# Will this change to a Trainium2 kernel pass its check?

The kernel runs 3 model parts in a row (starcoder3, gmlpb, pe) on the 8 cores of one Trainium2 chip. It is written with Tile and Bass and kept as a source tree under src/, which a build step joins into one file. The check builds it, runs it in the instruction-level simulator with the race detector on, and compares the outputs with a reference. The source before the change passes.

## The change

~~~diff
--- a/src/common/collect.py
+++ b/src/common/collect.py
@@ -3,7 +3,7 @@
 def shifted(k, count, shift, rows):
     return k.mem["wide"][0:count, 128 - shift : 128 - shift + rows]
 def add_parts(k, bank, received, rows, extra, between=lambda i: None):
-    psum = k.bank(bank)[0:rows, 0 : received[0].shape[-1]]
+    psum = k.bank(bank)[0:rows, :]
     pairs = [(picker(k, t, rows), part) for t, part in enumerate(received)] + extra
     for i, (w, m) in enumerate(pairs):
         between(i)
--- a/src/common/parts.py
+++ b/src/common/parts.py
@@ -10,7 +10,7 @@
         k = self.k
         bank = self.banks.take(k.PE)
         each = ready if isinstance(ready, list) else [ready] + [None] * len(pairs)
-        psum = k.bank(bank)[0 : out.shape[0], 0 : out.shape[1]]
+        psum = k.bank(bank)[0 : out.shape[0], :]
         for i, (w, m) in enumerate(pairs):
             k.PE.wait(each[i])
             product = k.pe.matmul(psum, w, m, start=i == 0, stop=i == len(pairs) - 1)
--- a/src/common/weave.py
+++ b/src/common/weave.py
@@ -1,5 +1,4 @@
 from src.common.order import section
-from src.common.setup import idle
 def weave(k, att, steps, heads, mixed_out, pieces, act_turns=lambda i: i % 3 == 2):
     mixed, n = {}, len(steps)
     for i in range(n + 2):
@@ -24,14 +23,12 @@
                 mixed[u] = att.out_credit[before.bank] = k.ACT.mark(k.act.copy(out, psum))
         yield i
     return mixed
-def run(k, name, att, banks, iterations, it, mix, before=None, after=None, spare=0):
+def run(k, name, att, banks, iterations, it, mix, before=None, after=None):
     with section(k, name):
         if before:
             before()
         for _ in range(iterations):
             next(it)
-        if spare:
-            idle(k, spare, banks)
         att.over(mix)
         banks.over(k)
         if after:
--- a/src/gmlpb/layer.py
+++ b/src/gmlpb/layer.py
@@ -64,6 +64,5 @@
         pe_layer.early_loads(k, "tables", "gm_zr01")
         rows.collect(k, 0, "gm_x")
         block(k, 1, lambda: k.mem["gm_x"][:], meet, lambda: k.rest.send(meet, range(2)))
-        pe_layer.early_loads(k, "repeated", "gm_zr11")
-    low.write()
+    return low
 
--- a/src/pe/attend.py
+++ b/src/pe/attend.py
@@ -8,7 +8,6 @@
 from src.pe.config import COLS, DIM, HEADS, P, TILES, TOKENS
 from src.pe.owned import scale
 OUT = BANKS["mixed"]
-EXTRA = 7
 def query_tile(k, t, head):
     m, dims, bank = k.mem, slice(DIM * head, DIM * head + DIM), OUT
     return Tile(
@@ -34,8 +33,8 @@
         if i == 2:
             scaled.append(scale(k, 0))
         t, one = divmod(i - HEADS - 2, HEADS)
-        if i >= EXTRA and extra:
-            others = [lambda mixed, one=extra.pop(0): one(banks)]
+        if extra and i >= 7:
+            others = [lambda mixed, work=extra.pop(0): work(banks)]
         else:
             others = [lambda mixed: idle(k, (5, 4, 3, 3, 2)[min(i, 4)], banks)]
         return ([lambda mixed: project(t, one, mixed)] if 0 <= t < TILES else []) + others
@@ -48,6 +47,12 @@
             for piece in pieces(i):
                 piece(mixed)
         yield
-    run_woven(k, "pe_att", att, banks, HEADS * TILES + 3, everything(), "pe_mix")
+    def early():
+        for name in weights.buffers:
+            k.ACT.mark(k.act.copy(m[name][:, 0:1], m["minus_half"][:, 0:1]))
+            k.DVE.mark(k.dve.tensor_copy(m[name][:, 1:2], m["minus_half"][:, 0:1]))
+        k.ACT.wait_own()
+        k.DVE.wait_own()
+    run_woven(k, "pe_att", att, banks, HEADS * TILES + 3, everything(), "pe_mix", early)
     assert COLS == HEADS and TOKENS == P * TILES
 
--- a/src/pe/config.py
+++ b/src/pe/config.py
@@ -7,5 +7,4 @@
 SCALE = 0.125
 UP_BLOCKS = HIDDEN // CORES // P
 COLS = WIDTH // 512
-QUARTER = WIDTH // 4
 
--- a/src/pe/layer.py
+++ b/src/pe/layer.py
@@ -6,7 +6,7 @@
 from src.common.setup import idle, table, warm
 from src.gmlpb import rows
 from src.pe import attend, enter, loads, mlp, owned, qkv
-from src.pe.config import COLS, QUARTER, TILES, WIDTH
+from src.pe.config import COLS, TILES
 def early_loads(k, name, behind):
     repeated = [("pe_scales", ("ls_a", "ls_m")), ("pe_bias", ("b_o", "b_down"))]
     what = {
@@ -25,17 +25,16 @@
 def gather(k, meet, name):
     for half in range(2):
         meet.gather_turned(k.mem[f"{name}{half}"][:], k.mem[f"{name}_own{half}"])
-def run(k):
+def run(k, before):
     m = k.mem
     y1 = Output(k, "y1", lambda t: m["gm_y"][16 * t : 16 * t + 16, :], 512, k.outs[1][:, :], range(4))
-    quarters = [m[f"pe_out{q}"] for q in range(WIDTH // QUARTER)]
-    y2 = LastOutput(k, quarters, lambda t, cols: m[f"pe_y{cols.start // QUARTER}"][16 * t : 16 * t + 16, :], k.outs[2], range(TILES))
+    halves = [m[f"pe_out{j}"] for j in range(COLS)]
+    y2 = LastOutput(k, halves, lambda t, cols: m[f"pe_y{cols.start // 512}"][16 * t : 16 * t + 16, :], k.outs[2], range(TILES))
     recv = [m[f"pe_recv{t}{j}"][:] for t in range(TILES) for j in range(COLS)]
     high = [k.rest.output(range(2))] + [k.rest.output(range(t, t + 1)) for t in range(2, 5)]
-    roots = [one.all[:] for one in (y1, *high)] + [one[:] for one in quarters]
+    roots = [one.all[:] for one in (y1, *high)] + [half[:] for half in halves]
     outs = [m[f"pe_h{i}"][:] for i in range(2)] + recv + [m[f"pe_h2{i}"][:] for i in range(2)] + roots
-    outs += [m[f"pe_mlp_recv{t}{q}"][:] for q in range(len(quarters)) for t in range(TILES)]
-    n = len(outs) - (TILES - 1) * len(quarters) + 2
+    n = len(outs) + len(recv) + 2
     rows.collect(k, 1, "gm_y")
     with meeting(k, outs + k.rest.buffers(range(2, 5)), n=n, phases=2, roots=len(roots)) as meet:
         k.rest.fill("pe_norm")
@@ -48,7 +47,8 @@
         k.rest.fill("pe_h")
         late_loads(k)
         k.rest.sums(5)
-        y1.write()
+        for one in (*before, y1):
+            one.write()
         qkv.run(k)
         table(k, ACT.Exp)
         k.rest.send(meet, range(4, 5))
@@ -63,7 +63,7 @@
         with section(k, "pe_mid"):
             sums, turns, spare = Ring([0, 1]), Ring([2, 3]), Ring([4])
             owned.collect_attention(k, sums)
-            idle(k, 8, spare)
+            idle(k, 12, spare)
             owned.norm(k, turns)
             sums.over(k)
             turns.over(k)
@@ -76,7 +76,7 @@
         for one in high[2:]:
             one.send(meet)
         owned.base(k, 1, lambda cols: m["pe_x4"][:, cols])
-        warm(k, 18, "pe_h2")
+        warm(k, 21, "pe_h2")
         for one in high[1:]:
             one.write()
         with section(k, "pe_mlp"):
@@ -85,13 +85,11 @@
             mlp.down(k, parts, ready)
             banks.over(k)
             parts.banks.over(k)
-        for q in range(len(quarters)):
-            meet.scatter_rows(*((m[f"pe_mlp_recv{t}{q}"][:], m[f"pe_mlp_part{t}{q}"][:]) for t in range(TILES)))
+        send_parts(k, meet, [(t, j) for j in range(COLS) for t in range(TILES)])
         warm(k, 6, "end")
-        for q in range(len(quarters)):
-            with section(k, f"pe_end{q}"):
-                received = [f"pe_mlp_recv{t}{q}" for t in range(TILES)]
-                k.over(owned.collect_piece(k, received, QUARTER * q, m[f"pe_y{q}"][:], Ring([q])), f"pe_y{q}")
-            y2.send(meet, q)
-            y2.write(q)
+        for j in range(COLS):
+            with section(k, f"pe_end{j}"):
+                k.over(owned.collect_piece(k, j, m[f"pe_y{j}"][:], Ring([j])), f"pe_y{j}")
+            y2.send(meet, j)
+            y2.write(j)
 
--- a/src/pe/mlp.py
+++ b/src/pe/mlp.py
@@ -1,6 +1,6 @@
 from src.common.kern import ACT
 from src.common.rows import by_tile, natural
-from src.pe.config import HALF, KT, P, QUARTER, TILES, TOKENS, UP_BLOCKS, WIDTH
+from src.pe.config import COLS, HALF, KT, P, TILES, TOKENS, UP_BLOCKS
 def up(k, banks):
     m, points, used = k.mem, [], [banks.take(k.PE) for _ in range(UP_BLOCKS)]
     for half in range(2):
@@ -19,9 +19,9 @@
     return points
 def down(k, parts, ready):
     m = k.mem
-    for q in range(WIDTH // QUARTER):
+    for j in range(COLS):
         for t in range(TILES):
-            name, cols = f"pe_mlp_part{t}{q}", slice(QUARTER * q, QUARTER * (q + 1))
+            cols = slice(512 * j, 512 * j + 512)
             pairs = [(m["pe_hid"][:, b, P * t : P * t + P], m["pe_wdown"][:, b, cols]) for b in range(UP_BLOCKS)]
-            parts.group(name, m[name][:], pairs, ready)
+            parts.group(f"pe_part{t}{j}", m[f"pe_part{t}{j}"][:], pairs, ready)
 
--- a/src/pe/owned.py
+++ b/src/pe/owned.py
@@ -18,18 +18,17 @@
     for b in range(w.shape[1]):
         point = k.DVE.mark(k.dve.tensor_tensor(w[:, b, :], w[:, b, :], k.mem["pe_scales"][:, which, :], OP.mult))
     return point
-def collect_piece(k, received, first, out, banks):
-    m, bank, parts = k.mem, banks.take(k.PE), [k.mem[name][:] for name in received]
-    psum, summed = add_parts(k, bank, parts, ROWS, [])
+def collect_piece(k, j, out, banks):
+    m, bank, cols = k.mem, banks.take(k.PE), slice(512 * j, 512 * j + 512)
+    psum, summed = add_parts(k, bank, [m[f"pe_recv{t}{j}"][:] for t in range(TILES)], ROWS, [])
     k.DVE.wait(summed)
-    cols = slice(first, first + parts[0].shape[-1])
     point = k.DVE.mark(k.dve.tensor_tensor(out, psum, m["pe_x4"][:, cols], OP.add))
     banks.free(point)
     return point
 def collect_attention(k, banks):
     for j in range(COLS):
         x4, stats = k.mem["pe_x4"][:, 512 * j : 512 * j + 512], k.mem["small"][0:ROWS, 12 + 6 * j : 18 + 6 * j]
-        collect_piece(k, [f"pe_recv{t}{j}" for t in range(TILES)], 512 * j, x4, banks)
+        collect_piece(k, j, x4, banks)
         k.DVE.wait_own()
         k.DVE.mark(k.dve.bn_stats(stats, x4))
 def norm(k, turns):
--- a/src/pe/plan.py
+++ b/src/pe/plan.py
@@ -1,5 +1,5 @@
 from src.common.kern import BF16, F32
-from src.pe.config import COLS, HALF, KT, QUARTER, ROWS, TILES, TOKENS, UP_BLOCKS, WIDTH
+from src.pe.config import COLS, HALF, KT, ROWS, TILES, TOKENS, UP_BLOCKS, WIDTH
 from src.starcoder3.plan import RA, RB, RC, RD, RE, RF, SLOT
 def place(k, places):
     at, s = k.mem.place, places["att"]
@@ -32,16 +32,13 @@
     at("pe_mix", [128, TOKENS], BF16, places["mix"], ("pe_att", "pe_att"))
     for t in range(TILES):
         for j in range(COLS):
-            at(f"pe_part{t}{j}", [128, 512], BF16, RA + 12800 + 2048 * t + 1024 * j, ("pe_att", "pe_mid"))
-            at(f"pe_recv{t}{j}", [128, 512], BF16, RA + 18944 + 2048 * t + 1024 * j, ("pe_in", "pe_mid"))
+            at(f"pe_part{t}{j}", [128, 512], BF16, RA + 12800 + 2048 * t + 1024 * j, ("pe_att", "pe_mlp"))
+            at(f"pe_recv{t}{j}", [128, 512], BF16, RA + 18944 + 2048 * t + 1024 * j, ("pe_in", "pe_mlp"))
     at("pe_x4", [ROWS, WIDTH], F32, RA + 25088, ("pe_in", "pe_mlp"))
     at("pe_n2", [ROWS, WIDTH], BF16, RD + 29696, ("pe_mid", "pe_mid"))
     at("pe_hid", [128, UP_BLOCKS, TOKENS], BF16, places["mix"] + 768, ("pe_mlp", "pe_mlp"))
-    for q in range(WIDTH // QUARTER):
-        at(f"pe_y{q}", [ROWS, QUARTER], BF16, RD + 31744 + 512 * q, ("pe_mlp", "end"))
-        at(f"pe_out{q}", [128, TILES, QUARTER], BF16, RB + SLOT + 1536 * q, ("pe_in", "end"))
-        for t in range(TILES):
-            at(f"pe_mlp_recv{t}{q}", [128, QUARTER], BF16, RB + 512 * (TILES * q + t), ("pe_in", "pe_mlp"))
-            at(f"pe_mlp_part{t}{q}", [128, QUARTER], BF16, RB + 3 * SLOT + 512 * (TILES * q + t), ("pe_mlp", "pe_mlp"))
+    for j in range(COLS):
+        at(f"pe_y{j}", [ROWS, 512], BF16, RD + 31744 + 1024 * j, ("pe_mlp", "end"))
+        at(f"pe_out{j}", [128, TILES, 512], BF16, RB + SLOT + 3072 * j, ("pe_in", "end"))
     assert COLS == 2
 
--- a/src/schedule.py
+++ b/src/schedule.py
@@ -25,6 +25,6 @@
     layer.queries(k)
     layer.attention(k)
     layer.mlp(k)
-    gm_layer.run(k)
-    pe_layer.run(k)
+    low = gm_layer.run(k)
+    pe_layer.run(k, [low])
 
--- a/src/starcoder3/attend.py
+++ b/src/starcoder3/attend.py
@@ -55,8 +55,8 @@
     def mixed_out(self, t):
         psum = self.k.bank(OUT)[:, 0 : P * HEADS].rearrange("q (h t) -> q h t", h=HEADS)
         return self.k.mem["sc_mix"][:, :, P * t : P * t + P], psum
-    def run(self, name, iterations, before=None, spare=0):
-        run_woven(self.k, name, self.att, self.banks, iterations, self.it, "sc_mix", before, self.over, spare)
+    def run(self, name, iterations, before=None):
+        run_woven(self.k, name, self.att, self.banks, iterations, self.it, "sc_mix", before, self.over)
 def send(k, meet, t, pieces=range(COLS)):
     cols = slice(512 * pieces.start, 512 * pieces.stop)
     meet.scatter_rows((k.mem[f"sc_recv{t}"][:, cols], k.mem[f"sc_part{t}"][:, cols]))
--- a/src/starcoder3/layer.py
+++ b/src/starcoder3/layer.py
@@ -48,9 +48,9 @@
     queries = q.Queries(k)
     m, woven = k.mem, attend.Woven(k, queries)
     outs = [m[f"sc_recv{t}"][:] for t in range(TILES)] + [m[f"sc_h2{c.name}{g}"][:] for c in CHUNKS for g in range(PIECES)]
-    woven.run("sc_att0", 5, lambda: queries.run(woven.att), spare=5)
+    woven.run("sc_att0", 5, lambda: queries.run(woven.att))
     with meeting(k, outs, n=len(outs) + 1, phases=3) as meet:
-        woven.run("sc_att0b", 3, spare=3)
+        woven.run("sc_att0b", 3)
         attend.send(k, meet, 0)
         woven.run("sc_att0c", 2)
         attend.send(k, meet, 1)
@@ -78,7 +78,7 @@
             parts.banks.over(k)
         k.stream.hold([f"sc_h2A{PIECES - 1}"])
         k.stream.send([loads.w_up(k, 3)])
-        warm(k, 6, "up")
+        warm(k, 5, "up")
         attend.send(k, meet, TILES - 1)
         meet.phase_over()
         k.stream.hold([f"sc_recv{TILES - 1}"])
~~~

## Review

The diff removes quarter pieces in pe, moves low.write, widens psum slices and adds an early step writing weights buffers. What order of phases, sends, collections and writes does src/pe/layer.py set before the change, and where does the new write loop fall?

~~~text
$ cat -n src/pe/layer.py | sed -n '1,80p'
1	from src.common.exchange import meeting
2	from src.common.kern import ACT
3	from src.common.order import Ring, section
4	from src.common.parts import Parts
5	from src.common.root import LastOutput, Output
6	from src.common.setup import idle, table, warm
7	from src.gmlpb import rows
8	from src.pe import attend, enter, loads, mlp, owned, qkv
9	from src.pe.config import COLS, QUARTER, TILES, WIDTH
10	def early_loads(k, name, behind):
11	    repeated = [("pe_scales", ("ls_a", "ls_m")), ("pe_bias", ("b_o", "b_down"))]
12	    what = {
13	        "tables": lambda: [loads.tables(k)],
14	        "qkv": lambda: [loads.w_qkv(k)],
15	        "o": lambda: [loads.weights(k, "o")],
16	        "repeated": lambda: [loads.repeated(k, *one) for one in repeated],
17	    }
18	    k.stream.hold([behind])
19	    k.stream.send(what[name]())
20	def late_loads(k):
21	    k.stream.send([loads.weights(k, "down"), loads.weights(k, "up")])
22	def send_parts(k, meet, pieces):
23	    for t, j in pieces:
24	        meet.scatter_rows((k.mem[f"pe_recv{t}{j}"][:], k.mem[f"pe_part{t}{j}"][:]))
25	def gather(k, meet, name):
26	    for half in range(2):
27	        meet.gather_turned(k.mem[f"{name}{half}"][:], k.mem[f"{name}_own{half}"])
28	def run(k):
29	    m = k.mem
30	    y1 = Output(k, "y1", lambda t: m["gm_y"][16 * t : 16 * t + 16, :], 512, k.outs[1][:, :], range(4))
31	    quarters = [m[f"pe_out{q}"] for q in range(WIDTH // QUARTER)]
32	    y2 = LastOutput(k, quarters, lambda t, cols: m[f"pe_y{cols.start // QUARTER}"][16 * t : 16 * t + 16, :], k.outs[2], range(TILES))
33	    recv = [m[f"pe_recv{t}{j}"][:] for t in range(TILES) for j in range(COLS)]
34	    high = [k.rest.output(range(2))] + [k.rest.output(range(t, t + 1)) for t in range(2, 5)]
35	    roots = [one.all[:] for one in (y1, *high)] + [one[:] for one in quarters]
36	    outs = [m[f"pe_h{i}"][:] for i in range(2)] + recv + [m[f"pe_h2{i}"][:] for i in range(2)] + roots
37	    outs += [m[f"pe_mlp_recv{t}{q}"][:] for q in range(len(quarters)) for t in range(TILES)]
38	    n = len(outs) - (TILES - 1) * len(quarters) + 2
39	    rows.collect(k, 1, "gm_y")
40	    with meeting(k, outs + k.rest.buffers(range(2, 5)), n=n, phases=2, roots=len(roots)) as meet:
41	        k.rest.fill("pe_norm")
42	        enter.stats(k)
43	        enter.norm(k)
44	        gather(k, meet, "pe_h")
45	        owned.base(k, 0, lambda cols: m["gm_y"][0:48, :])
46	        k.rest.send(meet, range(2, 4))
47	        y1.send(meet)
48	        k.rest.fill("pe_h")
49	        late_loads(k)
50	        k.rest.sums(5)
51	        y1.write()
52	        qkv.run(k)
53	        table(k, ACT.Exp)
54	        k.rest.send(meet, range(4, 5))
55	        high[0].send(meet)
56	        attend.run(k, k.rest.pieces(3))
57	        send_parts(k, meet, [(t, j) for t in range(TILES) for j in range(COLS)])
58	        k.rest.sums(2)
59	        k.sends.hold([f"pe_recv{TILES - 1}{COLS - 1}"])
60	        high[1].send(meet)
61	        high[0].write()
62	        warm(k, 6, "pe_parts")
63	        with section(k, "pe_mid"):
64	            sums, turns, spare = Ring([0, 1]), Ring([2, 3]), Ring([4])
65	            owned.collect_attention(k, sums)
66	            idle(k, 8, spare)
67	            owned.norm(k, turns)
68	            sums.over(k)
69	            turns.over(k)
70	            spare.over(k)
71	        table(k, ACT.Gelu_apprx_tanh)
72	        gather(k, meet, "pe_h2")
73	        meet.phase_over()
74	        with section(k, "pe_scale"):
75	            owned.scale(k, 1)
76	        for one in high[2:]:
77	            one.send(meet)
78	        owned.base(k, 1, lambda cols: m["pe_x4"][:, cols])
79	        warm(k, 18, "pe_h2")
80	        for one in high[1:]:
~~~

src/pe/layer.py line 40 opened a meeting with outs, n, phases and roots. How does src/common/exchange.py use n and these lists, and who increments and waits on its semaphores?

~~~text
$ cat -n src/common/exchange.py | sed -n '1,55p'
1	from contextlib import contextmanager
2	from concourse import bass, mybir
3	from concourse.libnrt import PhysicalAddress, get_dma_mask_from_physical, logical_to_physical_core_id
4	from src.common.kern import CORES, EVERYONE
5	class Meeting:
6	    def __init__(self, k, cc, n, phases, roots):
7	        self.k, self.cc, self.turn, self.sources = k, cc, 0, []
8	        self.locals, self.root_locals = list(cc.sems[n : n + phases]), list(cc.sems[n + phases : n + phases + roots])
9	        self.local = self.locals.pop(0) if phases else None
10	    def to_root(self, out, pieces):
11	        sem, local = self.cc.sems[self.turn], self.root_locals.pop(0) if self.root_locals else None
12	        self.turn += 1
13	        for arm in self.k.tc.SwitchCoreId([mybir.EngineType.Pool]):
14	            rank = arm.logical % CORES
15	            places = [logical_to_physical_core_id(arm.logical - rank + r, arm.node_id_4) for r in range(CORES)]
16	            root = PhysicalAddress.from_phys(places[0], node_id=arm.node_id_4)
17	            masks = [get_dma_mask_from_physical(place, places[0]) for place in places]
18	            moves = []
19	            for piece, rows in pieces:
20	                moves.append(([bass.Src(rows)], [bass.Dst(piece(rank), rid=root.rid, pnc=root.pnc, write_sem=sem.sem)]))
21	            self.cc.remote_dma_fused([bass.RemoteDMATransfer(dma_engine_mask=masks[rank], pieces=moves)], local_sem=local)
22	            if local:
23	                self.cc.wait_inc(local, bin(masks[rank]).count("1"), acquire_for_writing=[rows for _, rows in pieces])
24	            if rank == 0:
25	                self.cc.wait_inc(sem, sum(bin(mask).count("1") for mask in masks), acquire=[out])
26	    def exchange(self, out, mine, source=None, **pattern):
27	        self.exchanges([(out, mine, source)], **pattern)
28	    def exchanges(self, triples, **pattern):
29	        sem, total = self.cc.sems[self.turn], 0
30	        self.turn += 1
31	        for out, mine, source in triples:
32	            total += self.cc.remote_dma_broadcast_einops(out, mine, remote_sem=sem, local_sem=self.local, **pattern)
33	            self.sources.append(mine if source is None else source)
34	        self.cc.wait_inc(sem, total, acquire=[out for out, _, _ in triples])
35	    def phase_over(self):
36	        if self.local and self.sources:
37	            n = len(self.sources) * self.k.nc.gpsimd.remote_dma_broadcast_local_sem_inc
38	            self.cc.wait_inc(self.local, n, acquire_for_writing=self.sources)
39	        self.local, self.sources = self.locals.pop(0) if self.locals else None, []
40	    def gather(self, out, mine, pattern):
41	        self.exchange(out, mine, repeat=pattern)
42	    def scatter(self, out, mine, pattern, source=None):
43	        self.exchange(out, mine, source, rearrange=pattern)
44	    def gather_turned(self, all_, own):
45	        self.gather(all_.rearrange("q c b t -> q c (b t)"), own[:].rearrange("q b t -> q (b t)"), "R q f -> S q R f")
46	    def scatter_rows(self, *pairs):
47	        self.exchanges([(received, parts, None) for received, parts in pairs], rearrange="R (S p) f -> S (R p) f")
48	@contextmanager
49	def meeting(k, outs, stream=None, n=None, phases=0, roots=0):
50	    n = n or len(outs)
51	    with k.tc.collective(replica_groups=EVERYONE, shared_outs=outs, sems=n + phases + roots, stream=stream) as cc:
52	        one = Meeting(k, cc, n, phases, roots)
53	        yield one
54	        assert one.turn == n and not one.root_locals, "a semaphore of the meeting is not used"
55	        one.phase_over()
~~~

src/pe/plan.py lines 32 to 46 appear in the diff. What else does src/pe/plan.py place, at which offsets, and in which phase ranges does each name live?

~~~text
$ cat -n src/pe/plan.py | sed -n '1,46p'
1	from src.common.kern import BF16, F32
2	from src.pe.config import COLS, HALF, KT, QUARTER, ROWS, TILES, TOKENS, UP_BLOCKS, WIDTH
3	from src.starcoder3.plan import RA, RB, RC, RD, RE, RF, SLOT
4	def place(k, places):
5	    at, s = k.mem.place, places["att"]
6	    at("pe_wqkv", [128, KT, 384], BF16, RC, ("gm_1", "pe_in"))
7	    at("pe_wo", [128, 1, WIDTH], BF16, RC + 2 * SLOT, ("gm_1", "pe_att"))
8	    at("pe_wup", [128, KT, 512], BF16, RE + 8192, ("pe_in", "pe_mlp"))
9	    at("pe_wdown", [128, UP_BLOCKS, WIDTH], BF16, RF, ("pe_in", "pe_mlp"))
10	    at("pe_scales", [128, 2, WIDTH], BF16, RC + 3 * SLOT + 1024, ("pe_in", "pe_mlp"))
11	    at("pe_bias", [ROWS, 2, WIDTH], BF16, RC + SLOT + 1024, ("pe_in", "pe_mlp"))
12	    at("pe_rot_raw", [128, 2, TILES, 32], BF16, RC + 2 * SLOT + 4096, ("gm_1", "pe_in"))
13	    at("pe_rot_wide", [128, 2, TILES, 128], BF16, RC + 2 * SLOT + 4480, ("gm_1", "pe_in"))
14	    at("pe_cos", [128, TOKENS], BF16, RC + 4 * SLOT, ("gm_1", "pe_in"))
15	    at("pe_sin", [128, TOKENS], BF16, RC + 4 * SLOT + 1024, ("gm_1", "pe_in"))
16	    at("pe_n", [ROWS, 512], BF16, places["h2own"], ("pe_in", "pe_in"))
17	    for i in range(2):
18	        at(f"pe_h_own{i}", [128, HALF, ROWS], BF16, places["h2own"] + 1024 + 384 * i, ("pe_in", "pe_in"))
19	        at(f"pe_h2_own{i}", [128, HALF, ROWS], BF16, places["h2own"] + 1792 + 384 * i, ("pe_mid", "pe_mid"))
20	        at(f"pe_h{i}", [128, 8, HALF, ROWS], BF16, RA + 3072 * i, ("pe_in", "pe_in"))
21	        at(f"pe_h2{i}", [128, 8, HALF, ROWS], BF16, RA + 6144 + 3072 * i, ("pe_in", "pe_mlp"))
22	    at("pe_q", [128, TOKENS], BF16, s, ("pe_in", "pe_att"))
23	    at("pe_k", [128, TOKENS], BF16, s + 768, ("pe_in", "pe_att"))
24	    at("pe_v", [128, TILES, 128], BF16, s + 1536, ("pe_in", "pe_att"))
25	    for i in range(3):
26	        at(f"pe_raw{i}", [128, TOKENS], BF16, s + 7680 + 768 * i, ("pe_in", "pe_in"))
27	        at(f"pe_p{i}", [128, TOKENS], BF16, s + 7680 + 768 * i, ("pe_att", "pe_att"))
28	        at(f"pe_pT{i}", [128, TOKENS], BF16, s + 9984 + 768 * i, ("pe_att", "pe_att"))
29	    for i in range(4):
30	        turn = s + 9984 + 768 * i if i < 3 else places["mix"] + 768
31	        at(f"pe_turn{i}", [128, TOKENS], BF16, turn, ("pe_in", "pe_in"))
32	    at("pe_mix", [128, TOKENS], BF16, places["mix"], ("pe_att", "pe_att"))
33	    for t in range(TILES):
34	        for j in range(COLS):
35	            at(f"pe_part{t}{j}", [128, 512], BF16, RA + 12800 + 2048 * t + 1024 * j, ("pe_att", "pe_mid"))
36	            at(f"pe_recv{t}{j}", [128, 512], BF16, RA + 18944 + 2048 * t + 1024 * j, ("pe_in", "pe_mid"))
37	    at("pe_x4", [ROWS, WIDTH], F32, RA + 25088, ("pe_in", "pe_mlp"))
38	    at("pe_n2", [ROWS, WIDTH], BF16, RD + 29696, ("pe_mid", "pe_mid"))
39	    at("pe_hid", [128, UP_BLOCKS, TOKENS], BF16, places["mix"] + 768, ("pe_mlp", "pe_mlp"))
40	    for q in range(WIDTH // QUARTER):
41	        at(f"pe_y{q}", [ROWS, QUARTER], BF16, RD + 31744 + 512 * q, ("pe_mlp", "end"))
42	        at(f"pe_out{q}", [128, TILES, QUARTER], BF16, RB + SLOT + 1536 * q, ("pe_in", "end"))
43	        for t in range(TILES):
44	            at(f"pe_mlp_recv{t}{q}", [128, QUARTER], BF16, RB + 512 * (TILES * q + t), ("pe_in", "pe_mlp"))
45	            at(f"pe_mlp_part{t}{q}", [128, QUARTER], BF16, RB + 3 * SLOT + 512 * (TILES * q + t), ("pe_mlp", "pe_mlp"))
46	    assert COLS == 2
~~~

Hazards open: loss of the repeated loads, pe_recv and pe_part reuse, wider psum, meeting counts, the later low.write. Where else are repeated, pe_scales, pe_bias or early_loads named?

~~~text
$ grep -rnE 'early_loads|late_loads|"repeated"|pe_scales|pe_bias|def repeated|loads\.repeated|add_parts|collect_piece|\.group\(|Parts\(' src
src/starcoder3/down.py:1:from src.common.collect import add_parts, picker, shifted
src/starcoder3/down.py:10:        parts.group(f"sc_low_part{t}", m[f"sc_low_part{t}"][:], pairs)
src/starcoder3/down.py:12:        parts.group(f"sc_high_part{t}", m[f"sc_high_part{t}"][:, 512 * (j - 1) : 512 * j], pairs)
src/starcoder3/down.py:21:    psum, summed = add_parts(k, bank, received, rows, residual)
src/starcoder3/down.py:35:    psum, summed = add_parts(k, bank, received, rows, [])
src/starcoder3/layer.py:60:        woven.extra = [lambda mixed, j=j: residual.collect_piece(k, A, j, woven.banks) for j in range(COLS)]
src/starcoder3/layer.py:67:        parts = Parts(k, Ring(BANKS["rest"]), ("act",))
src/starcoder3/layer.py:104:            residual.collect_piece(k, B, j, sums)
src/starcoder3/layer.py:111:        parts = Parts(k, Ring(BANKS["low"]))
src/starcoder3/layer.py:113:            down.group(k, parts, t, 0)
src/starcoder3/rest.py:17:            parts = Parts(k, Ring(BANKS["rest"]), ("act",))
src/starcoder3/rest.py:19:                down.group(k, parts, g // PIECES, 1 + g % PIECES)
src/starcoder3/attend.py:27:    parts.group(f"sc_part{t}", m[f"sc_part{t}"][:, cols], pairs, ready)
src/starcoder3/attend.py:34:        self.parts = Parts(k, self.banks)
src/starcoder3/residual.py:1:from src.common.collect import add_parts
src/starcoder3/residual.py:10:def collect_piece(k, chunk, j, banks):
src/starcoder3/residual.py:13:    psum, summed = add_parts(k, bank, [m[f"sc_recv{t}"][:, cols] for t in chunk.tiles], rows, [])
src/pe/owned.py:1:from src.common.collect import add_parts
src/pe/owned.py:10:        bias = m["pe_bias"][:, which, :]
src/pe/owned.py:11:        k.DVE.mark(k.dve.tensor_tensor(bias, bias, m["pe_scales"][0:ROWS, which, :], OP.mult))
src/pe/owned.py:15:            k.DVE.mark(k.dve.tensor_tensor(m["pe_x4"][:, cols], before(cols), m["pe_bias"][:, which, cols], OP.add))
src/pe/owned.py:19:        point = k.DVE.mark(k.dve.tensor_tensor(w[:, b, :], w[:, b, :], k.mem["pe_scales"][:, which, :], OP.mult))
src/pe/owned.py:21:def collect_piece(k, received, first, out, banks):
src/pe/owned.py:23:    psum, summed = add_parts(k, bank, parts, ROWS, [])
src/pe/owned.py:32:        collect_piece(k, [f"pe_recv{t}{j}" for t in range(TILES)], 512 * j, x4, banks)
src/pe/layer.py:10:def early_loads(k, name, behind):
src/pe/layer.py:11:    repeated = [("pe_scales", ("ls_a", "ls_m")), ("pe_bias", ("b_o", "b_down"))]
src/pe/layer.py:16:        "repeated": lambda: [loads.repeated(k, *one) for one in repeated],
src/pe/layer.py:20:def late_loads(k):
src/pe/layer.py:49:        late_loads(k)
src/pe/layer.py:83:            banks, parts = Ring([0, 1, 2, 3]), Parts(k, Ring([4, 5, 6, 7]))
src/pe/layer.py:94:                k.over(owned.collect_piece(k, received, QUARTER * q, m[f"pe_y{q}"][:], Ring([q])), f"pe_y{q}")
src/pe/mlp.py:26:            parts.group(name, m[name][:], pairs, ready)
src/pe/plan.py:10:    at("pe_scales", [128, 2, WIDTH], BF16, RC + 3 * SLOT + 1024, ("pe_in", "pe_mlp"))
src/pe/plan.py:11:    at("pe_bias", [ROWS, 2, WIDTH], BF16, RC + SLOT + 1024, ("pe_in", "pe_mlp"))
src/pe/loads.py:4:def repeated(k, name, sources):
src/pe/attend.py:28:    parts, scaled = Parts(k, banks), []
src/pe/attend.py:32:        parts.group(f"pe_part{t}{j}", m[f"pe_part{t}{j}"][:], pairs, [[mixed[t], scaled]])
src/common/collect.py:5:def add_parts(k, bank, received, rows, extra, between=lambda i: None):
src/gmlpb/layer.py:42:    pe_layer.early_loads(k, ("qkv", "o")[b], f"gm_allstats{b}")
(42 lines in all)
~~~

The diff returns low from gmlpb's layer. What does src/gmlpb/layer.py do with low, with its sends and with the repeated loads that the change drops?

~~~text
$ cat -n src/gmlpb/layer.py | sed -n '1,68p'
1	from src.common.exchange import meeting
2	from src.common.order import section
3	from src.common.root import Output
4	from src.common.setup import turn_vectors, warm
5	from src.gmlpb import features, loads, positions, rows
6	from src.gmlpb.config import ROWS, TILES
7	from src.pe import enter
8	from src.pe import layer as pe_layer
9	from src.pe.config import SCALE
10	from src.starcoder3 import down
11	def vectors(k):
12	    with section(k, "gm_vectors"):
13	        turn_vectors(k, 1, 5, scaled=[("pe_b_q", SCALE)])
14	def late_weights(k, g):
15	    (a0, b0), (a1, b1) = (loads.w_out(k, b) for b in range(2))
16	    some = ([], [a0], [b0, b1], [a1])[g]
17	    if g == 3:
18	        k.stream.hold(["sc_low_recv3"])
19	    if some:
20	        k.stream.send(some)
21	def buffers(k, b):
22	    m = k.mem
23	    return [m[f"gm_{name}"][:] for name in (f"h{b}0", f"h{b}1", f"allstats{b}", f"zr{b}0", f"zr{b}1")]
24	def block(k, b, x, meet, late):
25	    m = k.mem
26	    rows.stats(k, b, x)
27	    k.rest.fill("gm_norm")
28	    rows.turn(k, b, x)
29	    for half in range(2):
30	        meet.gather(m[f"gm_h{b}{half}"][:], m[f"gm_h_own{half}"][:], "R q b t -> S q b R t")
31	    if b == 0:
32	        down.send(k, meet, "low", range(TILES, TILES + 1))
33	    rows.add_bias(k, b, x)
34	    positions.constants(k, b)
35	    k.rest.fill("gm_h")
36	    features.gates(k, b)
37	    stats, all_ = m["gm_stats"][:].rearrange("p t s -> p (t s)"), m[f"gm_allstats{b}"][:]
38	    meet.gather(all_.rearrange("p c t s -> p c (t s)"), stats, "R p f -> S p R f")
39	    if b:
40	        late()
41	    features.values(k, b)
42	    pe_layer.early_loads(k, ("qkv", "o")[b], f"gm_allstats{b}")
43	    if b == 0:
44	        down.last_low_rows(k, 3)
45	        late()
46	    if b:
47	        enter.tables(k)
48	        k.rest.fill("gm_stats1")
49	    else:
50	        for half in range(2):
51	            positions.transpose(k, 1, half)
52	            k.rest.fill(f"gm_stats0{half}")
53	    warm(k, 2, f"mix{b}", bank=3)
54	    features.mix(k, b)
55	    features.send(k, b, meet)
56	    k.rest.fill(f"gm_parts{b}")
57	def run(k):
58	    rows_ = lambda t: k.mem["sc_y0" if t < TILES else "sc_y0_last"][16 * t : 16 * t + 16, :]
59	    low = Output(k, "y0_low", rows_, 512, k.outs[0][:, 0:512], range(TILES + 1))
60	    outs = buffers(k, 0) + buffers(k, 1) + [k.mem[f"sc_low_recv{TILES}"][:]] + k.rest.buffers(range(2)) + [low.all[:]]
61	    with meeting(k, outs, n=len(outs) - 1, phases=2, roots=1) as meet:
62	        block(k, 0, lambda: k.mem["sc_y0"][0:ROWS, :], meet, lambda: low.send(meet))
63	        meet.phase_over()
64	        pe_layer.early_loads(k, "tables", "gm_zr01")
65	        rows.collect(k, 0, "gm_x")
66	        block(k, 1, lambda: k.mem["gm_x"][:], meet, lambda: k.rest.send(meet, range(2)))
67	        pe_layer.early_loads(k, "repeated", "gm_zr11")
68	    low.write()
~~~

The grep counted 42 lines, 40 printed; gmlpb/layer.py lines 64 and 67 match its pattern and fill the rest, so line 67 alone asked for the repeated loads. src/pe/layer.py lines 64 to 70 use owned.collect_attention and owned.norm. In src/pe/owned.py, what reads pe_recv, pe_scales and pe_bias, and after which waits?

~~~text
$ cat -n src/pe/owned.py | sed -n '1,45p'
1	from src.common.collect import add_parts
2	from src.common.flip import turn_rows
3	from src.common.kern import OP
4	from src.common.order import section
5	from src.common.norm_rows import aggregate, center_scale
6	from src.pe.config import COLS, HALF, ROWS, TILES
7	def base(k, which, before):
8	    m = k.mem
9	    with section(k, f"pe_base{which}"):
10	        bias = m["pe_bias"][:, which, :]
11	        k.DVE.mark(k.dve.tensor_tensor(bias, bias, m["pe_scales"][0:ROWS, which, :], OP.mult))
12	        k.DVE.wait_own()
13	        for j in range(COLS):
14	            cols = slice(512 * j, 512 * j + 512)
15	            k.DVE.mark(k.dve.tensor_tensor(m["pe_x4"][:, cols], before(cols), m["pe_bias"][:, which, cols], OP.add))
16	def scale(k, which):
17	    w = k.mem[("pe_wo", "pe_wdown")[which]]
18	    for b in range(w.shape[1]):
19	        point = k.DVE.mark(k.dve.tensor_tensor(w[:, b, :], w[:, b, :], k.mem["pe_scales"][:, which, :], OP.mult))
20	    return point
21	def collect_piece(k, received, first, out, banks):
22	    m, bank, parts = k.mem, banks.take(k.PE), [k.mem[name][:] for name in received]
23	    psum, summed = add_parts(k, bank, parts, ROWS, [])
24	    k.DVE.wait(summed)
25	    cols = slice(first, first + parts[0].shape[-1])
26	    point = k.DVE.mark(k.dve.tensor_tensor(out, psum, m["pe_x4"][:, cols], OP.add))
27	    banks.free(point)
28	    return point
29	def collect_attention(k, banks):
30	    for j in range(COLS):
31	        x4, stats = k.mem["pe_x4"][:, 512 * j : 512 * j + 512], k.mem["small"][0:ROWS, 12 + 6 * j : 18 + 6 * j]
32	        collect_piece(k, [f"pe_recv{t}{j}" for t in range(TILES)], 512 * j, x4, banks)
33	        k.DVE.wait_own()
34	        k.DVE.mark(k.dve.bn_stats(stats, x4))
35	def norm(k, turns):
36	    m, small = k.mem, k.mem["small"]
37	    mv = small[:, 50:52]
38	    half = [lambda name, i=i: m[name][:, 512 * i : 512 * i + 512] for i in range(2)]
39	    rstd = aggregate(k, small[0:ROWS, 12:24].rearrange("p (n s) -> p n s", s=6), mv[0:ROWS, :])
40	    scaled = [center_scale(k, half[i]("pe_n2"), half[i]("pe_x4"), mv, rstd) for i in range(2)]
41	    for g in range(2):
42	        own, blocks = m[f"pe_h2_own{g}"][:], range(HALF * g, HALF * g + HALF)
43	        gain, bias = (k.vec.columns(name)[:, HALF * g : HALF * g + HALF] for name in ("pe_g_m", "pe_b_m"))
44	        block = lambda b: m["pe_n2"][:, 128 * b : 128 * b + 128]
45	        k.over(turn_rows(k, own, block, blocks, scaled[g], gain, bias, turns, m["turn_temp"]), f"pe_h2_own{g}")
~~~

src/gmlpb/layer.py line 67 was the call that fetches pe_scales and pe_bias. What does loads.repeated in src/pe/loads.py fetch, and does another load there write either tensor?

~~~text
$ cat -n src/pe/loads.py | sed -n '1,18p'
1	from src.pe.config import P, WIDTH
2	def vectors(k):
3	    return [("pe_" + name, "pe_" + name) for name in ("g_a", "b_a", "g_m", "b_m", "b_q", "b_k", "b_v", "b_up")]
4	def repeated(k, name, sources):
5	    out, pairs = k.mem[name], []
6	    for i, source in enumerate(sources):
7	        pairs.append((out[:, i, :], k.ins["pe_" + source][:].unsqueeze(0).to_broadcast([out.shape[0], WIDTH])))
8	    return name, pairs
9	def tiles(dram):
10	    return dram.rearrange("(k p) f -> p k f", p=P)
11	def w_qkv(k):
12	    out = k.mem["pe_wqkv"]
13	    return "pe_wqkv", [(out[:, :, P * i : P * i + P], tiles(k.ins[f"pe_w_{name}"])) for i, name in enumerate("qkv")]
14	def weights(k, name):
15	    return f"pe_w{name}", [(k.mem[f"pe_w{name}"][:], tiles(k.ins[f"pe_w_{name}"]))]
16	def tables(k):
17	    out = k.mem["pe_rot_raw"]
18	    return "pe_rot_raw", [(out[:, i], k.ins["pe_" + n].rearrange("(i p) d -> p i d", p=P)) for i, n in enumerate(("cos", "sin"))]
~~~

src/pe/plan.py puts pe_scales at RC + 3 * SLOT + 1024 and pe_bias at RC + SLOT + 1024. What are RC and SLOT in src/starcoder3/plan.py, and which earlier tensors lie on those bytes?

~~~text
$ cat -n src/starcoder3/plan.py | sed -n '1,80p'
1	from src.common.kern import BF16, F32
2	from src.starcoder3.config import A, B, CHUNKS, COLS, HEADS, KT, P, PIECE, PIECES, ROWS, TILES, TOKENS, UP_BLOCKS, WIDTH
3	SLOT = 6144
4	RA, RB, RC, RD, RE, RF, S = 0, 31232, 61952, 92672, 129536, 147968, 166400
5	def place(k, s):
6	    at = k.mem.place
7	    weights(at)
8	    first_norm(at)
9	    for i, c in enumerate(CHUNKS):
10	        at(f"sc_x1{c.name}", [c.rows, WIDTH], BF16, s + 6144 * i, ("start", "end"))
11	    s += 12288
12	    at("sc_bias_kv", [4, P], BF16, s, ("start", "sc_kv"))
13	    places = {"bias0": s, "att": s + 4096, "mix": s + 16640, "h2own": s + 20480, "end": s + 24320}
14	    attention(at, places)
15	    for g in range(PIECES):
16	        at(f"sc_h2A_own{g}", [128, PIECE, A.rows], BF16, places["bias0"] + 2048 + 384 * g, ("sc_collectA", "sc_upA"))
17	        own = (places["h2own"] + 2560, places["end"] + 3200)[g // 2] + 576 * (g % 2)
18	        at(f"sc_h2B_own{g}", [128, PIECE, B.rows], BF16, own, ("sc_collectA", "sc_upA"))
19	        at(f"sc_h2A{g}", [128, 8, PIECE, A.rows], BF16, RA + 3200 * g, ("sc_collectA", "sc_upA"))
20	        at(f"sc_h2B{g}", [128, 8, PIECE, B.rows], BF16, RA + 12800 + 4608 * g, ("sc_collectA", "sc_upB"))
21	        at(f"sc_n2A{g}", [A.rows, P * PIECE], BF16, RB + 1536 * g, ("sc_collectA", "sc_collectA"))
22	        at(f"sc_n2B{g}", [B.rows, P * PIECE], BF16, RB + SLOT + 1536 * g, ("sc_collectA", "sc_upA"))
23	    at("sc_temp2", [128, PIECE * B.rows], F32, places["att"] + 11392, ("sc_collectA", "sc_upA"))
24	    for b in range(UP_BLOCKS):
25	        at(f"sc_hidA{b}", [128, 256], BF16, places["att"] + 512 * b, ("sc_upA", "gm_1"))
26	        at(f"sc_hidB{b}", [128, 384], BF16, places["att"] + 3072 + 768 * b, ("sc_upA", "pe_in"))
27	    for t in range(TILES):
28	        part = ("sc_collectA" if t == 4 else "sc_att", "sc_att" if t < 2 else "sc_collectA")
29	        at(f"sc_part{t}", [128, WIDTH], BF16, RB + SLOT * t, part)
30	        at(f"sc_recv{t}", [128, WIDTH], BF16, RC + SLOT * t, ("sc_att", "sc_collectA"))
31	        at(f"sc_low_part{t}", [128, 512], BF16, RB + SLOT * t, ("sc_upB", "gm_0"))
32	        at(f"sc_low_recv{t}", [128, 512], BF16, RC + SLOT * t, ("sc_upA", "gm_0"))
33	        at(f"sc_high_part{t}", [128, 512 * (COLS - 1)], BF16, RB + SLOT * t + 1024, ("gm_0", "gm_1" if t < 2 else "pe_in"))
34	        at(f"sc_high_recv{t}", [128, 512 * (COLS - 1)], BF16, RD + 5120 * t, ("gm_0" if t < 2 else "pe_in", "end"))
35	    at("sc_affine", [128, 4, KT], F32, places["end"] + 2560, ("start", "sc_upA"))
36	    at("vec_rows1", [128, 128], BF16, places["end"] + 2944, ("start", "sc_upA"))
37	    at("sc_affine_raw", [4 * PIECES, P * PIECE], BF16, RC + 4 * SLOT + 1280, ("start", "sc_ln1"))
38	    at("sc_y0", [16 * (TILES - 1), 512], BF16, places["end"], ("gm_0", "end"))
39	    at("sc_y0_last", [ROWS, 512], BF16, places["mix"] + 2560, ("gm_0", "gm_1"))
40	    return places
41	def weights(at):
42	    for g in range(4):
43	        at(f"sc_wk{g}", [128, 6, 256], BF16, RB + SLOT * g, ("start", "sc_kv"))
44	        at(f"sc_wv{g}", [128, 6, 256], BF16, RB + SLOT * g + 3072, ("start", "sc_kv"))
45	        at(f"sc_wq{g}", [128, 6, 384], BF16, RE + 4608 * g, ("start", "sc_q"))
46	        at(f"sc_wup{g}", [128, 6, 768], BF16, RD + 9216 * g, ("start", "sc_upB"))
47	    for h in range(HEADS):
48	        at(f"sc_wo{h}", [128, WIDTH], BF16, RF + SLOT * h, ("start", "sc_collectA"))
49	    for b in range(UP_BLOCKS):
50	        base, first = (RE, "sc_att") if b < 3 else (RF, "sc_upA")
51	        at(f"sc_wdlow{b}", [128, 512], BF16, base + SLOT * (b % 3), (first, "gm_0"))
52	        at(f"sc_wdhigh{b}", [128, WIDTH - 512], BF16, base + SLOT * (b % 3) + 1024, (first, "gm_1"))
53	def first_norm(at):
54	    at("sc_x_0", [ROWS, WIDTH // 2], BF16, RC, ("start", "sc_ln1"))
55	    at("sc_x_1", [ROWS, WIDTH // 2], BF16, RB + 4 * SLOT, ("start", "sc_ln1"))
56	    at("sc_temp1", [128, PIECE * B.rows], F32, RC + 4 * SLOT + 3072, ("start", "sc_ln1"))
57	    at("sc_n", [ROWS, WIDTH], BF16, RC + SLOT, ("start", "sc_ln1"))
58	    own = RC + 2 * SLOT
59	    for g in range(PIECES):
60	        at(f"sc_h1A_own{g}", [128, PIECE, A.rows], BF16, own + 384 * g, ("start", "sc_kv"))
61	        at(f"sc_h1B_own{g}", [128, PIECE, B.rows], BF16, own + 1536 + 576 * g, ("start", "sc_kv"))
62	        at(f"sc_h1A{g}", [128, 8, PIECE, A.rows], BF16, RA + 3200 * g, ("start", "sc_q"))
63	        at(f"sc_h1B{g}", [128, 8, PIECE, B.rows], BF16, RA + 12800 + 4608 * g, ("start", "sc_att"))
64	    at("sc_v_own", [128, 2, ROWS], BF16, RC + 2 * SLOT + 3840, ("start", "sc_kv"))
65	    at("sc_k_dup", [128, 8, ROWS], BF16, RC + 2 * SLOT + 4352, ("start", "sc_kv"))
66	    at("sc_v_dup", [ROWS, 8, 128], BF16, RC + 3 * SLOT, ("start", "sc_kv"))
67	    at("sc_rot_raw", [128, 2, TILES, 64], BF16, RC + 3 * SLOT + 2048, ("start", "sc_ln1"))
68	    at("vec_rows0", [128, 128], BF16, RC + 3 * SLOT + 4608, ("start", "sc_q"))
69	def attention(at, places):
70	    s = places["att"]
71	    at("sc_q", [128, HEADS, TOKENS], BF16, s, ("sc_q", "sc_att"))
72	    at("sc_kT", [128, TOKENS], BF16, s + 3840, ("sc_q", "sc_att"))
73	    at("sc_v", [128, TILES, 128], BF16, s + 5120, ("sc_kv", "sc_att"))
74	    for i in range(3):
75	        at(f"sc_p{i}", [128, 512], BF16, s + 6400 + 1024 * i, ("sc_att", "sc_att"))
76	        at(f"sc_pT{i}", [128, 512], BF16, s + 9472 + 1024 * i, ("sc_att", "sc_att"))
77	    for i in range(3):
78	        at(f"sc_raw{i}", [128, 384], BF16, RB + 4 * SLOT + 768 * i, ("sc_q", "sc_att"))
79	    for i in range(4):
80	        at(f"sc_turn{i}", [128, 384], BF16, RB + 4 * SLOT + 2304 + 768 * i, ("sc_q", "sc_att"))
~~~

The bytes of pe_scales and pe_bias were sc_recv3's and sc_recv1's, among others. Does any source or stub under lib/concourse raise when a read meets bytes last written through another tensor, or bytes that nothing wrote?

~~~text
$ grep -rnE '(?i)uninitiali[sz]ed|written through|last writ(er|ten)|other tensor'"'"'s|another tensor|read.{0,20}unwritten|never been written' lib/concourse
(library or docs, not printed)
~~~

The grep pointed to lib/concourse/bass_interp_rust.pyi line 461, on a check of reads that is on by default. What exactly does the check cover near line 461?

~~~text
$ cat -n lib/concourse/bass_interp_rust.pyi | sed -n '452,474p'
(library or docs, not printed)
~~~

The stub shows the read check on by default, raising on unwritten bytes or another tensor's. The dropped repeated loads weigh most. Does the check stop at pe_base0 on pe_scales and pe_bias?

## Verdict

1. The change reuses pe_part and pe_recv in the MLP, moves low.write, widens psum and removes src/gmlpb/layer.py line 67, early_loads "repeated".
2. That call filled pe_scales and pe_bias through src/pe/loads.py lines 4-8. The grep's 42 matches (40 printed; lines 64 and 67 fill the rest) and the diff show no other request for it; late_loads sends down and up.
3. src/pe/owned.py lines 10-11 read both tensors in pe_base0. Their bytes (RC + 3 * SLOT + 1024, RC + SLOT + 1024) were sc_recv3's and sc_recv1's.
4. lib/concourse/bass_interp_rust.pyi lines 461-463: by default a read of unwritten bytes, or another tensor's, raises.
5. pe_recv reuse: norm's statistics need both collected columns before h2 is gathered, and MLP parts follow h2, so remote rewrites likely follow the reads. Line 73's phase_over in src/pe/layer.py guards pe_part.
6. Counts: outs lose 14 (12 receivers, 2 roots), so n is 31 - 8 + 2 = 25 before and 17 + 6 + 2 = 25 after; sends likely stay equal.
7. Open, weighed less: low.write's queue place, narrower psum users and the second acquire. The bad read likely comes first.

Forecast: bad read.

## The check

~~~text
tile_stack_starcoder3_gmlpb_pe.py: 50 modules, 2040 lines
E   concourse.bass_interp.WorkerFailure: Worker process crashed during simulation: 2 (exit code 1), 3 (exit code 1), 4 (exit code 1), 5 (exit code 1), 6 (exit code 1), 7 (exit code 1), 8 (exit code 1)
E   Worker 2 raised RuntimeError: Attempt to read data for sbuf tensor timed_kernel/pe_bias_321 (id: 232) accessed memory that's potentially conflicting with
E     - timed_kernel/gm_wg1_275 (debug: Some(OpDebugInfo(OpDebugInfoData { op_name: None, tensorizer_id: None, filename: Some("tile_stack_starcoder3_gmlpb_pe.py"), lineno: Some(45), bass_funcname: Some("common_arena__Arena.place"), kernel_name: Some("test_tile_stack_starcoder3_gmlpb_pe:timed_kernel"), 
E     - timed_kernel/gm_wv1_276 (debug: Some(OpDebugInfo(OpDebugInfoData { op_name: None, tensorizer_id: None, filename: Some("tile_stack_starcoder3_gmlpb_pe.py"), lineno: Some(45), bass_funcname: Some("common_arena__Arena.place"), kernel_name: Some("test_tile_stack_starcoder3_gmlpb_pe:timed_kernel"), 
E    [len(self.mem_ids) = 281]
E   caused by RuntimeError: in instruction I-4583: OpDebugInfo(OpDebugInfoData { op_name: None, tensorizer_id: None, filename: Some("tile_stack_starcoder3_gmlpb_pe.py"), lineno: Some(117), bass_funcname: Some("common_kern__Engine.__getattr__.<locals>.call"), kernel_name: Some("test_tile_stack_starcoder3_gmlpb_pe:timed_kernel"), 
E   (The other workers' errors are in this exception's `raised`, and on stderr.)
1 failed
~~~

## Finding the cause

The run stopped on a read of pe_bias whose bytes conflict with gm_wg1 and gm_wv1, as the dropped load implies. In the changed src/gmlpb/layer.py, which lines end run, and where can the call stand?

~~~text
$ cat -n src/gmlpb/layer.py | sed -n '57,68p'
57	def run(k):
58	    rows_ = lambda t: k.mem["sc_y0" if t < TILES else "sc_y0_last"][16 * t : 16 * t + 16, :]
59	    low = Output(k, "y0_low", rows_, 512, k.outs[0][:, 0:512], range(TILES + 1))
60	    outs = buffers(k, 0) + buffers(k, 1) + [k.mem[f"sc_low_recv{TILES}"][:]] + k.rest.buffers(range(2)) + [low.all[:]]
61	    with meeting(k, outs, n=len(outs) - 1, phases=2, roots=1) as meet:
62	        block(k, 0, lambda: k.mem["sc_y0"][0:ROWS, :], meet, lambda: low.send(meet))
63	        meet.phase_over()
64	        pe_layer.early_loads(k, "tables", "gm_zr01")
65	        rows.collect(k, 0, "gm_x")
66	        block(k, 1, lambda: k.mem["gm_x"][:], meet, lambda: k.rest.send(meet, range(2)))
67	    return low
~~~

The message names gm_wg1 and gm_wv1 as the tensors on pe_bias's bytes. Who in the source now asks for the repeated loads?

~~~text
$ grep -rnE 'gm_w|early_loads\(|"repeated"|gm_zr' src
src/pe/layer.py:10:def early_loads(k, name, behind):
src/pe/layer.py:16:        "repeated": lambda: [loads.repeated(k, *one) for one in repeated],
src/gmlpb/layer.py:42:    pe_layer.early_loads(k, ("qkv", "o")[b], f"gm_allstats{b}")
src/gmlpb/layer.py:64:        pe_layer.early_loads(k, "tables", "gm_zr01")
src/gmlpb/plan.py:9:        at(f"gm_wg{b}", [128, KT, OWN], BF16, slot, ("sc_upA", last))
src/gmlpb/plan.py:10:        at(f"gm_wv{b}", [128, KT, WIDE], BF16, slot + 1536, ("sc_upA", last))
src/gmlpb/plan.py:11:        at(f"gm_wouta{b}", [128, CORES, 512], BF16, RD + (10240, 27648)[b], ("gm_0", last))
src/gmlpb/plan.py:12:        at(f"gm_woutb{b}", [128, CORES // 2, 512], BF16, RD + (18432, 22528)[b], ("gm_0", last))
src/gmlpb/plan.py:13:        at(f"gm_wposT{b}", [128, TILES, 512], BF16, wide, ("sc_upA", last))
src/gmlpb/plan.py:16:        at(f"gm_wpos{b}", [128, TILES, 512], BF16, RB + SLOT * (3 + b) + 1024, ("sc_upA", "sc_upB"))
src/gmlpb/plan.py:21:        at(f"gm_wperm{b}", [128, TILES, 512], BF16, RB + SLOT * (0 if b == 0 else 2) + 1024, ("sc_upA", "sc_upB"))
src/gmlpb/plan.py:35:        at(f"gm_zr{b}0", [128, CORES, ROWS], BF16, high + 4608 + 1024 * b, ("gm_0", "gm_1"))
src/gmlpb/plan.py:36:        at(f"gm_zr{b}1", [128, CORES + 1, ROWS], BF16, high + (11776, 13824)[b], ("gm_0", "gm_1"))
src/gmlpb/features.py:23:        w, stop = m[f"gm_wg{b}"][:, n * half + i, :], half == 1 and i == n - 1
src/gmlpb/features.py:33:                last = k.pe.matmul(psum, m[f"gm_wv{b}"][:, kt, P * i : P * i + P], h, start=kt == 0, stop=kt == KT - 1)
src/gmlpb/features.py:57:                    n, w = m[f"gm_n{half}"][:, t % 2, P * i : P * i + P], m[f"gm_wposT{b}"][:, t, :]
src/gmlpb/features.py:70:    meet.scatter(m[f"gm_zr{b}0"][:], m["gm_z0"][:], pattern)
src/gmlpb/features.py:71:    half, received = BLOCKS[1][1], m[f"gm_zr{b}1"]
src/gmlpb/features.py:76:    pairs = [(m[f"gm_zr{b}0"][:, r, :], m[f"gm_wouta{b}"][:, r, :]) for r in range(CORES)]
src/gmlpb/features.py:77:    pairs += [(m[f"gm_zr{b}1"][:, 2 * i + 1, :], m[f"gm_woutb{b}"][:, i, :]) for i in range(CORES // 2)]
src/gmlpb/loads.py:27:    return f"gm_wpos{b}", [(k.mem[f"gm_wpos{b}"][:], k.ins[f"gmlpb_w_pos{b}"].rearrange("(t q) p -> q t p", q=P))]
src/gmlpb/loads.py:31:    return [(f"gm_wg{b}", [(k.mem[f"gm_wg{b}"][:], cols(HALF))]), (f"gm_wv{b}", [(k.mem[f"gm_wv{b}"][:, :, 0:OWN], cols(0))])]
src/gmlpb/loads.py:34:    one, two = k.mem[f"gm_wouta{b}"], k.mem[f"gm_woutb{b}"]
src/gmlpb/loads.py:38:    return [(f"gm_wouta{b}", [(one[:], by_core[0:first])]), (f"gm_woutb{b}", halves)]
src/gmlpb/positions.py:8:        pairs = [(m[f"gm_wperm{b}"][:, q, :], m[f"gm_wpos{b}"][:, q, :]) for q in range(TILES)]
src/gmlpb/positions.py:18:            blocks = [m[f"gm_wperm{b}"][:, q, P * t : P * t + P] for t in range(TILES)]
src/gmlpb/positions.py:22:            out = m[f"gm_wposT{b}"][:].rearrange("k n (c t p) -> k n t c p", t=TILES, p=16)[:, :, q]
src/gmlpb/positions.py:26:    m, wv = k.mem, k.mem[f"gm_wv{b}"]
src/gmlpb/positions.py:28:        k.over(k.ACT.mark(k.act.copy(wv[:, :, OWN:WIDE], wv[:, :, BLOCKS[1][0] : OWN])), f"gm_wv{b}")
src/gmlpb/positions.py:31:            last = k.pe.matmul(sums, m["ones"][:], m[f"gm_wposT{b}"][:, t, :], start=t == 0, stop=t == TILES - 1)
~~~

The file ends its block at line 66 and returns low at line 67; the grep shows that early_loads is now called at lines 42 and 64 alone, neither with repeated. Does restoring that call behind gm_zr11 let the changed kernel pass?

The message names a read of pe_bias whose bytes were last written through gm_wg1 and gm_wv1, so no load had filled pe_bias. The read is likely src/pe/owned.py line 11 in pe_base0, where DVE multiplies pe_bias by pe_scales. The loads of both tensors are made in src/pe/layer.py by early_loads under the name "repeated" (line 16). A grep over the whole of src/ shows early_loads called at src/gmlpb/layer.py lines 42 and 64 alone, with "qkv" or "o" and "tables". The change removed the third call, early_loads(k, "repeated", "gm_zr11"), beside low.write(), when it moved the write of low into the pe layer.

~~~diff
--- a/src/gmlpb/layer.py
+++ b/src/gmlpb/layer.py
@@ -64,5 +64,6 @@
         pe_layer.early_loads(k, "tables", "gm_zr01")
         rows.collect(k, 0, "gm_x")
         block(k, 1, lambda: k.mem["gm_x"][:], meet, lambda: k.rest.send(meet, range(2)))
+        pe_layer.early_loads(k, "repeated", "gm_zr11")
     return low
 
~~~

The build likely succeeds and pe_bias and pe_scales should be filled before pe_base0 reads them, so the conflicting read should go away. The kernel likely passes; the second receive into pe_recv and the later write of low are parts that the run has not yet tested.

~~~text
tile_stack_starcoder3_gmlpb_pe.py: 50 modules, 2041 lines
Relative error of output 0 in the simulator: 5.286e-03
Relative error of output 1 in the simulator: 7.751e-03
Relative error of output 2 in the simulator: 8.249e-03
1 passed
~~~

## Why

The change removes early_loads(k, "repeated", "gm_zr11") from src/gmlpb/layer.py. Under that name src/pe/layer.py sends the loads of pe_scales and pe_bias, and the changed source makes no call with it, while base in src/pe/owned.py still reads both tensors. The first run stopped on a read of pe_bias whose bytes had last been written through gm_wg1 and gm_wv1. The printed message names neither pe_scales nor a line of owned.py, so that the read was the one in pe_base0 is likely, not shown. The second run restored that one call, kept the rest of the change, and passed. In these runs the kernel failed where the request for the two loads was missing and passed where it stood, with their definition and readers present both times.

Read before the verdict: src/pe/layer.py:1-80, src/common/exchange.py:1-55, src/pe/plan.py:1-46, src/gmlpb/layer.py:1-68, src/pe/owned.py:1-45, src/pe/loads.py:1-18, src/starcoder3/plan.py:1-80, lib/concourse/bass_interp_rust.pyi:452-474.
